# Will this change to a Trainium2 kernel pass its check?

The kernel runs 3 model parts in a row (ditl, mixerb, mamba370) on the 8 cores of one Trainium2 chip. It is written with Tile and Bass and kept as a source tree under src/, which a build step joins into one file. The check builds it, runs it in the instruction-level simulator with the race detector on, and compares the outputs with a reference. The source before the change passes.

## The change

~~~diff
--- a/src/ditl/attention.py
+++ b/src/ditl/attention.py
@@ -1,7 +1,7 @@
 from src.common import exchange
 from src.common.kit import ACT, ALU, AX, bf16, f32
 T_AT, A_AT = (1, 2, 4, 6), (3, 5, 7, 8)
-M_AT, C_AT, X_AT = (1, 2, 3, 5), (4, 6, 9, 10), (8, 12)
+M_AT, C_AT, X_AT = (1, 2, 3, 4), (7, 8, 11, 12), (10, 14)
 T_BANK = (4, 7)
 def scores(k, c, half):
     t, p = k.t, k.pe
@@ -14,8 +14,8 @@
         p.matmul(f32(k, u), lhsT=t.qT[hs, q0:q0 + 128], rhs=t.kT[hs, :], start=True, stop=True).then_inc(k.PE, 1)
     c.pe += 4
     c.scores = c.pe - 3
-def weigh(k, c, half, behind):
-    t, p, v, p0, a0, d0 = k.t, k.pe, k.dve, c.pe, c.act, c.dve
+def weigh(k, c, half, between, behind):
+    t, p, v, a0, d0 = k.t, k.pe, k.dve, c.act, c.dve
     g = lambda n: getattr(t, n + str(half))
     mx, sm, rc, mix, pr, pT = *(g(n) for n in ("mx", "sm", "rc", "mix")), t.pr, t.pT
     def maximum(u):
@@ -57,17 +57,21 @@
         k.pool.wait_ge(k.DVE, d0 + X_AT[i])
         exchange.scatter_tile(k, c, g("mixR")[:, i, :], mix[:, i, :], f"mix{half}{'ab'[i]}")
     for u in range(4):
+        maximum(u)
         exponential(u)
-    c.act = a0 + 4
+    c.act, c.dve = a0 + 4, d0 + 4
+    between(k, c)
     behind(k, c)
-    maximum(0), maximum(1), maximum(2), copied(0), maximum(3), copied(1), normalized(0), copied(2), copied(3), normalized(1)
+    p0 = c.pe
+    copied(0), copied(1), normalized(0), copied(2), copied(3), normalized(1)
     transposed(0), transposed(1), result(0), transposed(2), result(1), transposed(3), result(2), result(3)
-    c.pe, c.dve = p0 + 8, d0 + 12
+    c.pe, c.dve = p0 + 8, d0 + 14
     c.bank[0:4] = [(k.ACT, a0 + 1 + u) for u in range(4)]
-    c.bank[4], c.bank[7], c.bank[6] = (k.DVE, d0 + C_AT[2]), (k.DVE, d0 + C_AT[3]), (k.DVE, d0 + 12)
+    c.bank[4], c.bank[7], c.bank[6] = (k.DVE, d0 + C_AT[2]), (k.DVE, d0 + C_AT[3]), (k.DVE, d0 + 14)
 def prepare(k, c, half):
     t, p, v, a0, d0 = k.t, k.pe, k.dve, c.act, c.dve
     mx, sm = getattr(t, f"mx{half}"), getattr(t, f"sm{half}")
+    k.pe.wait_ge(k.ACT, c.qT0)
     scores(k, c, half)
     for u in range(4):
         v.wait_ge(k.PE, c.scores + u)
--- a/src/ditl/config.py
+++ b/src/ditl/config.py
@@ -4,8 +4,8 @@
 COND, BMA = 0, 8
 BQ, BK, BUP, BO, BDN, BMB = 0, 1, 2, 6, 14, 22
 GATE1, SHIFT2, SCALE2, GATE2 = 0, 8, 16, 24
-L_COND, L_X, L_WMA, L_WK, L_WQ, L_VB, L_PICK, L_WV, L_WMB, L_WO, L_WUP, L_WDN = 0, (1, 2, 3, 4), 5, 6, 7, 8, 9, 10, 11, 12, 13, 14
-ON_ACT = 3
+L_COND, L_X, L_WMA, L_WK, L_WQ, L_VB, L_WV, L_WMB, L_PICK, L_WO, L_WUP, L_WDN = 0, (1, 2, 3, 4), 5, 6, 7, 8, 9, 10, 11, 12, 13, 14
+ON_ACT = 5
 END = 15
 def rows(src, n=None):
     return src.rearrange("(n p) -> n p", p=128)
@@ -26,9 +26,9 @@
         [(t.wk[:], chunks(g("w_k")))],
         [(t.wq[:], chunks(g("w_q")))],
         vec + [(t.bv[:], rows(g("b_v")))],
-        [(t.pick[:, 16:32], t.id[:, bass.ds(pid * 16, 16)])],
         [(t.wv[:], chunks(g("w_v")))],
         [(t.wmB[:], wm[:, :, bass.ds(pid * 512 + 2048, 512)]), (t.vrowB2[:], rows(g("b_mod")[bass.ds(pid * 512 + 2048, 512)]))],
+        [(t.pick[:, 16:32], t.id[:, bass.ds(pid * 16, 16)])],
         [(t.wo[:], chunks(g("w_o")))],
         [(t.wup[:], chunks(g("w_up")))],
         [(t.wdn[:], chunks(g("w_down")))],
--- a/src/ditl/plan.py
+++ b/src/ditl/plan.py
@@ -10,7 +10,7 @@
     ("sg", [128, 8], F32), ("sc", [128, 8], BF16), ("mineA", [128, 2], F32), ("mA", [128, 8, 2], F32), ("mineB", [128, 4], F32), ("mB", [128, 8, 4], F32),
     ("g1", [128, 8], F32), ("st", [128, 4, 2, 6], F32), ("mv", [128, 4, 2], F32), ("ve", [128, 4], F32), ("rs", [128, 4], F32),
     ("mcols", [128, 6, 8], F32), ("mhl", [128, 2, 6, 8], BF16), ("mrows", [128, 6, 256], F32), ("pick", [128, 48], BF16),
-    ("qT", [128, 512], BF16), ("kT", [128, 512], BF16), ("val", [128, 4, 128], BF16),
+    ("bq8", [128, 1], F32), ("qT", [128, 512], BF16), ("kT", [128, 512], BF16), ("val", [128, 4, 128], BF16),
     ("pr", [128, 4, 512], BF16), ("pT", [128, 2, 2, 4, 128], BF16),
 ]
 def of_half(h):
--- a/src/ditl/qkv.py
+++ b/src/ditl/qkv.py
@@ -7,8 +7,10 @@
     k.dve.wait_ge(k.PE, at)
     k.dve.wait_ge(k.DVE, c.vcolB)
     k.dve.tensor_scalar(t.qT[:, half * 256:half * 256 + 256], f32(k, Q, 256), t.vcolB[:, cfg.BQ:cfg.BQ + 1], 0.125, ALU.add, ALU.mult).then_inc(k.DVE, 1)
-    c.dve = c.qT = c.dve + 1
-    c.bank[Q] = (k.DVE, c.dve)
+    k.dve.tensor_scalar(t.bq8[:], t.vcolB[:, cfg.BQ:cfg.BQ + 1], 0.125, None, ALU.mult).then_inc(k.DVE, 1)
+    c.qT, c.bq8 = c.dve + 1, c.dve + 2
+    c.dve += 2
+    c.bank[Q] = (k.DVE, c.qT)
 def keys_and_queries(k, c):
     t, p, p0, a0 = k.t, k.pe, c.pe, c.act
     p.wait_ge(*c.bank[K])
@@ -53,5 +55,9 @@
         mm = p.matmul(f32(k, Q, 256), lhsT=t.wq[:, kk, :], rhs=t.hT[:, kk, 0:256], start=kk == 0, stop=kk == 7)
     mm.then_inc(k.PE, 1)
     c.pe += 1
-    query_bias(k, c, 0, c.pe)
+    k.act.wait_ge(k.PE, c.pe)
+    k.act.wait_ge(k.DVE, c.bq8)
+    k.act.activation(t.qT[:, 0:256], f32(k, Q, 256), ACT.Identity, bias=t.bq8[:], scale=0.125).then_inc(k.ACT, 1)
+    c.act = c.qT0 = c.act + 1
+    c.bank[Q] = (k.ACT, c.act)
 
--- a/src/mixerb/token_mix.py
+++ b/src/mixerb/token_mix.py
@@ -24,18 +24,20 @@
         p.wait_ge(k.ACT, a0 + 1 + j)
         for i in range(2):
             for c0, n in PARTS:
-                mm = p.matmul(acc(i, c0, n), lhsT=wtd[:, j, i * 128:i * 128 + 128], rhs=t.tg[:, j, c0:c0 + n], start=False, stop=j == 2)
+                if j == 0:
+                    p.wait_ge(*c.bank[4 + 2 * i + (c0 > 0)])
+                mm = p.matmul(acc(i, c0, n), lhsT=wtd[:, j, i * 128:i * 128 + 128], rhs=t.tg[:, j, c0:c0 + n], start=j == 0, stop=j == 2)
             if j == 2 or i == 1:
                 mm.then_inc(k.PE, 1)
+    def residual():
+        p.wait_ge(x_arrival, exchange.ARRIVED)
+        for i in range(2):
+            for c0, n in PARTS:
+                q = c0 // 256
+                p.matmul(acc(i, c0, n), lhsT=t.id[:], rhs=tile(x, i)[:, q:q + n // 256, :], start=False, stop=False)
     wait(k, p, cfg.l_tok(b))
-    p.wait_ge(x_arrival, exchange.ARRIVED)
-    for i in range(2):
-        for c0, n in PARTS:
-            q = c0 // 256
-            p.wait_ge(*c.bank[4 + 2 * i + (c0 > 0)])
-            p.matmul(acc(i, c0, n), lhsT=t.id[:], rhs=tile(x, i)[:, q:q + n // 256, :], start=True, stop=False)
     p.wait_ge(getattr(k.X, f"th{b}"), exchange.ARRIVED)
-    up(0), up(1), up(2), down(0), down(1), down(2)
+    up(0), up(1), up(2), down(0), down(1), residual(), down(2)
     k.act.wait_ge(k.DVE, c.vcolM)
     for j in range(3):
         k.act.wait_ge(k.PE, p0 + UP_AT[j])
--- a/src/schedule.py
+++ b/src/schedule.py
@@ -25,16 +25,15 @@
     static = dcfg.loads(k, 0)
     k.at = stream.table([len(b) for b in static + mcfg.loads(k) + bcfg.loads(k, 0)])
     stream.issue(k, k.act, static, 0, dcfg.ON_ACT)
-    stream.issue(k, k.sp, static, dcfg.ON_ACT, dcfg.L_WMA)
     pid = k.sp.partition_id()
     bundles = dcfg.loads(k, pid) + mcfg.loads(k) + bcfg.loads(k, pid)
     def load(first, last, behind):
         k.sp.wait_ge(getattr(k.L, behind), LEFT)
         stream.issue(k, k.sp, bundles, first, last)
-    stream.issue(k, k.sp, bundles, dcfg.L_WMA, dcfg.L_PICK)
+    stream.issue(k, k.sp, bundles, dcfg.L_WMA, dcfg.L_WV)
     ditl_front(k, c)
     k.sp.wait_ge(k.DVE, c.ident)
-    load(dcfg.L_PICK, dcfg.L_WUP, "modA")
+    load(dcfg.L_WV, dcfg.L_WUP, "modA")
     load(dcfg.L_WUP, dcfg.END, "mix1b")
     ditl_back(k, c)
     k.sp.wait_ge(k.PE, c.mod_read)
@@ -81,26 +80,29 @@
     warm.spin(k, c, 2, 7)
     norm1.modulate(k, c)
     qkv.keys_and_queries(k, c)
-    mod.product(k, c, t.wmB, 4, dcfg.L_WMB, 7)
-    c.mod_read = c.pe
-    mod.columns(k, c, dcfg.L_WMB, t.vrowB2[:], t.vcolB[:, 22:26], 5)
-    k.dve.wait_ge(k.DVE, c.dve)
-    mod.send(k, c, t.mineB, t.mB, t.vcolB[:, dcfg.BMB:dcfg.BMB + 4], 7, c.mod_read, "modB")
     attention.scores(k, c, 1)
     qkv.values(k, c)
-    attention.weigh(k, c, 1, qkv.copy_values)
+    mod.product(k, c, t.wmB, 4, dcfg.L_WMB, 4)
+    c.mod_read = c.pe
+    attention.weigh(k, c, 1, second_modulation, qkv.copy_values)
+def second_modulation(k, c):
+    t = k.t
+    mod.columns(k, c, dcfg.L_WMB, t.vrowB2[:], t.vcolB[:, 22:26], 7)
+    k.dve.wait_ge(k.DVE, c.dve)
+    mod.send(k, c, t.mineB, t.mB, t.vcolB[:, dcfg.BMB:dcfg.BMB + 4], 4, c.mod_read, "modB")
 def ditl_back(k, c):
     bfold.constants(k, c)
+    warm.spin(k, c, 2, 5)
     oproj.own_rows(k, c, 1, 3)
     own = c.pe
+    mod.gathered(k, c)
     qkv.queries(k, c)
-    mod.gathered(k, c)
     mod.along_rows(k, c, mod.GATE1, 2)
     rows1 = (k.ACT, c.act)
     oproj.prepare(k, c, 1, 3, own, rows1)
     mod.along_rows(k, c, mod.SCALE2, 5)
-    warm.spin(k, c, 3, 7)
     oproj.emit(k, c, 1, 5, 3)
+    warm.spin(k, c, 3, 1)
     norm2.statistics(k, c, 1, 2)
     norm2.emit(k, c, 1, 2, 5)
     attention.prepare(k, c, 0)
@@ -117,10 +119,11 @@
     mlp.down(k, c, 1, 0, hid, (0, 1))
     mlp.down(k, c, 1, 1, hid, (4, 5))
     mfold.columns(k, c, 6)
-    mfold.token_rows(k, c, 0, 2)
     oproj.emit(k, c, 0, 7, 6)
     finish.emit(k, c, 1, 1)
     finish.send(k, c, 1)
+    mfold.token_rows(k, c, 0, 2)
+    warm.spin(k, c, 3, 4)
 def mixer(k, c):
     t = k.t
     x, sums, full, arrival = t.y01[:96, :], t.yss1[:96, :], t.y0f1, k.X.y01
@@ -133,17 +136,18 @@
             finish.prepare(k, c, 0)
             mfold.bias(k, c, 0, 5)
             mfold.gain(k, c, 0)
-            warm.spin(k, c, 6, 0)
+            warm.spin(k, c, 8, 0)
         else:
             mlp.down(k, c, 0, 0, c.hid0, (2, 3))
             bfold.vectors(k, c, 3)
             mfold.bias(k, c, 1, 5)
             mfold.gain(k, c, 1)
-            warm.spin(k, c, 4, 0)
         token_mix.emit(k, c, b, full, arrival)
         if b == 1:
             bfold.diagonals(k, c)
+        warm.spin(k, c, 7, 2)
         channel_norm.emit(k, c, b)
+        warm.spin(k, c, 2, 2)
         channel_mlp.emit(k, c, b)
         if b == 0:
             mlp.up(k, c, 0, (4, 5))
~~~

## Review

The diff replaces the VectorE query bias in queries() with a ScalarE activation that reads a new tile bq8, and it reorders value and modulation products. Which banks, counters and waits do keys_and_queries, values, copy_values and queries use in src/ditl/qkv.py?

~~~text
$ cat -n src/ditl/qkv.py | sed -n '1,60p'
1	from src.common.kit import ACT, ALU, f32
2	from src.common.stream import wait
3	from src.ditl import config as cfg
4	K, V, Q = 4, 5, 6
5	def query_bias(k, c, half, at):
6	    t = k.t
7	    k.dve.wait_ge(k.PE, at)
8	    k.dve.wait_ge(k.DVE, c.vcolB)
9	    k.dve.tensor_scalar(t.qT[:, half * 256:half * 256 + 256], f32(k, Q, 256), t.vcolB[:, cfg.BQ:cfg.BQ + 1], 0.125, ALU.add, ALU.mult).then_inc(k.DVE, 1)
10	    c.dve = c.qT = c.dve + 1
11	    c.bank[Q] = (k.DVE, c.dve)
12	def keys_and_queries(k, c):
13	    t, p, p0, a0 = k.t, k.pe, c.pe, c.act
14	    p.wait_ge(*c.bank[K])
15	    p.wait_ge(*c.bank[Q])
16	    wait(k, p, cfg.L_WK)
17	    wait(k, p, cfg.L_WQ)
18	    for kk in range(8):
19	        p.wait_ge(k.DVE, c.hT + kk)
20	        mk = p.matmul(f32(k, K), lhsT=t.wk[:, kk, :], rhs=t.hT[:, kk, :], start=kk == 0, stop=kk == 7)
21	        mq = p.matmul(f32(k, Q, 256), lhsT=t.wq[:, kk, :], rhs=t.hT[:, kk, 256:512], start=kk == 0, stop=kk == 7)
22	    mk.then_inc(k.PE, 1)
23	    mq.then_inc(k.PE, 1)
24	    k.act.wait_ge(k.PE, p0 + 1)
25	    k.act.wait_ge(k.DVE, c.vcolB)
26	    k.act.activation(t.kT[:], f32(k, K), ACT.Identity, bias=t.vcolB[:, cfg.BK:cfg.BK + 1]).then_inc(k.ACT, 1)
27	    c.pe, c.act = p0 + 2, a0 + 1
28	    c.kT = a0 + 1
29	    c.bank[K] = (k.ACT, a0 + 1)
30	    query_bias(k, c, 1, p0 + 2)
31	def values(k, c):
32	    t, p = k.t, k.pe
33	    p.wait_ge(*c.bank[V])
34	    wait(k, p, cfg.L_WV)
35	    wait(k, p, cfg.L_VB)
36	    for tt in range(4):
37	        out = f32(k, V)[:, tt * 128:tt * 128 + 128]
38	        p.matmul(out, lhsT=t.ones[0:1, :], rhs=t.bv[:], start=tt == 0, stop=False)
39	        for kk in range(8):
40	            mm = p.matmul(out, lhsT=t.hT[:, kk, tt * 128:tt * 128 + 128], rhs=t.wv[:, kk, :], start=False, stop=kk == 7 and tt == 3)
41	    mm.then_inc(k.PE, 1)
42	    c.pe = c.values = c.pe + 1
43	def copy_values(k, c):
44	    t = k.t
45	    k.act.wait_ge(k.PE, c.values)
46	    k.act.copy(t.val[:].rearrange("p t c -> p (t c)"), f32(k, V)).then_inc(k.ACT, 1)
47	    c.act = c.val = c.act + 1
48	    c.bank[V] = (k.ACT, c.act)
49	def queries(k, c):
50	    t, p = k.t, k.pe
51	    p.wait_ge(*c.bank[Q])
52	    for kk in range(8):
53	        mm = p.matmul(f32(k, Q, 256), lhsT=t.wq[:, kk, :], rhs=t.hT[:, kk, 0:256], start=kk == 0, stop=kk == 7)
54	    mm.then_inc(k.PE, 1)
55	    c.pe += 1
56	    query_bias(k, c, 0, c.pe)
~~~

Bank 5 holds the values until copy_values (lines 43 to 48), bank 6 is Q, and query_bias writes c.qT and c.bank[6]. The diff's schedule hunks move mod.product, mod.columns and mod.send among these. What order of engine work and loads does src/schedule.py give before the change, up to the start of ditl_back?

~~~text
$ cat -n src/schedule.py | sed -n '14,93p'
14	R2 = (max(end_of(R1), end_of(RM)), dplan.of_half(1) + dplan.of_half(0))
15	R3 = (end_of(R2), dplan.RESULT + mplan.WEIGHTS + bplan.WEIGHTS)
16	RB = (R2[0], bplan.ACTS)
17	REGIONS = [RA, RL, RT, R0, R1, RM, R2, R3, RB]
18	ARRIVALS = ["modA", "modB", "mix1a", "mix1b", "mix0a", "mix0b", "h21", "h20", "rs1a", "rs1b", "rs0a", "rs0b", "y01", "y00",
19	            "th0", "th1", "c0a", "c0b", "c1a", "c1b", "xn0", "xn1", "xT", "ba", "bb", "y2"]
20	GATES = ["modA", "mix1b", "h21", "th0"]
21	def emit(k):
22	    c = start_counts(k)
23	    c.wcu = [0, 0]
24	    t = k.t
25	    static = dcfg.loads(k, 0)
26	    k.at = stream.table([len(b) for b in static + mcfg.loads(k) + bcfg.loads(k, 0)])
27	    stream.issue(k, k.act, static, 0, dcfg.ON_ACT)
28	    stream.issue(k, k.sp, static, dcfg.ON_ACT, dcfg.L_WMA)
29	    pid = k.sp.partition_id()
30	    bundles = dcfg.loads(k, pid) + mcfg.loads(k) + bcfg.loads(k, pid)
31	    def load(first, last, behind):
32	        k.sp.wait_ge(getattr(k.L, behind), LEFT)
33	        stream.issue(k, k.sp, bundles, first, last)
34	    stream.issue(k, k.sp, bundles, dcfg.L_WMA, dcfg.L_PICK)
35	    ditl_front(k, c)
36	    k.sp.wait_ge(k.DVE, c.ident)
37	    load(dcfg.L_PICK, dcfg.L_WUP, "modA")
38	    load(dcfg.L_WUP, dcfg.END, "mix1b")
39	    ditl_back(k, c)
40	    k.sp.wait_ge(k.PE, c.mod_read)
41	    load(mcfg.FIRST, mcfg.l_down(0), "h21")
42	    x = mixer(k, c)
43	    load(mcfg.l_down(0), len(bundles), "th0")
44	    mamba(k, c, x)
45	    e = k.pool
46	    for n in ("y01", "y00", "xn1", "y2"):
47	        e.wait_ge(getattr(k.X, n), ARRIVED)
48	    e.wait_ge(k.sent, c.sent)
49	    e.wait_ge(k.DVE, c.dve)
50	    e.wait_ge(k.ACT, c.act)
51	    e.wait_ge(k.PE, c.pe)
52	    e.nop().then_inc(k.end, 1)
53	    stored = {"y0f1": "y01", "y0f0": "y00", "y1f": "xn1", "y2f": "y2"}
54	    done = {(getattr(k.X, x), ARRIVED): [getattr(t, n)[:]] for n, x in stored.items()}
55	    done[(k.end, 1)] = [getattr(t, n)[:] for n in vars(t) if n not in stored] + [k.banks[:]]
56	    return done
57	def ditl_front(k, c):
58	    t = k.t
59	    setup.first(k, c)
60	    setup.rest(k, c)
61	    mod.silu_cond(k, c)
62	    norm1.stats_on_act(k, c, 0)
63	    norm1.stats(k, c, 1)
64	    g = c.pool
65	    norm1.stats(k, c, 2)
66	    mod.product(k, c, t.wmA, 2, dcfg.L_WMA, 4)
67	    at = c.pe
68	    mod.columns(k, c, dcfg.L_WMA, t.vrowA2[:], t.vcolA[:, 8:10], 5)
69	    k.dve.wait_ge(k.DVE, c.dve)
70	    mod.send(k, c, t.mineA, t.mA, t.vcolA[:, dcfg.BMA:dcfg.BMA + 2], 4, at, "modA")
71	    norm1.scale(k, c, 0, g - 1, ALU.add)
72	    warm.spin(k, c, 2, 7)
73	    norm1.scale(k, c, 1, g)
74	    warm.spin(k, c, 2, 7)
75	    norm1.stats(k, c, 3)
76	    norm1.scale(k, c, 2, g + 1)
77	    warm.spin(k, c, 3, 7)
78	    norm1.scale(k, c, 3, g + 2)
79	    mod.columns(k, c, dcfg.L_VB, t.vrowB[:], t.vcolB[:, 0:22], 5)
80	    c.vcolB = c.dve
81	    warm.spin(k, c, 2, 7)
82	    norm1.modulate(k, c)
83	    qkv.keys_and_queries(k, c)
84	    mod.product(k, c, t.wmB, 4, dcfg.L_WMB, 7)
85	    c.mod_read = c.pe
86	    mod.columns(k, c, dcfg.L_WMB, t.vrowB2[:], t.vcolB[:, 22:26], 5)
87	    k.dve.wait_ge(k.DVE, c.dve)
88	    mod.send(k, c, t.mineB, t.mB, t.vcolB[:, dcfg.BMB:dcfg.BMB + 4], 7, c.mod_read, "modB")
89	    attention.scores(k, c, 1)
90	    qkv.values(k, c)
91	    attention.weigh(k, c, 1, qkv.copy_values)
92	def ditl_back(k, c):
93	    bfold.constants(k, c)
~~~

The qkv.py lines showed that c.bank entries guard banks 4, 5 and 6. The diff passes bank 4 to mod.product and bank 7 to mod.columns in a new second_modulation. Which banks do product, columns, send and gathered wait for and release in src/ditl/modulation.py?

~~~text
$ cat -n src/ditl/modulation.py | sed -n '1,75p'
1	from src.common import exchange
2	from src.common.kit import ACT, ALU, bf16, f32
3	from src.common.stream import wait
4	from src.ditl import config as cfg
5	def silu_cond(k, c):
6	    t, p0, a0, d0 = k.t, c.pe, c.act, c.dve
7	    wait(k, k.pe, cfg.L_COND)
8	    k.pe.wait_ge(k.DVE, c.ident)
9	    k.pe.transpose(bf16(k, 5, 8), t.vrowA[:], t.id[:8, :8]).then_inc(k.PE, 1)
10	    k.dve.wait_ge(k.PE, p0 + 1)
11	    k.dve.tensor_copy(t.vcolA[:, 0:8], bf16(k, 5, 8)).then_inc(k.DVE, 1)
12	    cond = t.vcolA[:, cfg.COND:cfg.COND + 8]
13	    k.act.wait_ge(k.DVE, d0 + 1)
14	    k.act.activation(t.sg[:], cond, ACT.Tanh, scale=0.5).then_inc(k.ACT, 1)
15	    k.dve.wait_ge(k.ACT, a0 + 1)
16	    k.dve.tensor_scalar(t.sg[:], t.sg[:], 0.5, 0.5, ALU.mult, ALU.add).then_inc(k.DVE, 1)
17	    k.dve.wait_ge(k.DVE, d0 + 2)
18	    k.dve.tensor_tensor(t.sc[:], t.sg[:], cond, ALU.mult).then_inc(k.DVE, 1)
19	    c.pe, c.act, c.dve = p0 + 1, a0 + 1, d0 + 3
20	    c.sc = d0 + 3
21	    c.bank[5] = (k.DVE, d0 + 1)
22	def columns(k, c, load, src, dst, bank):
23	    n = src.shape[0]
24	    wait(k, k.pe, load)
25	    k.pe.wait_ge(*c.bank[bank])
26	    k.pe.transpose(bf16(k, bank, n), src, k.t.id[:n, :n]).then_inc(k.PE, 1)
27	    k.dve.wait_ge(k.PE, c.pe + 1)
28	    k.dve.tensor_copy(dst, bf16(k, bank, n)).then_inc(k.DVE, 1)
29	    c.pe, c.dve = c.pe + 1, c.dve + 1
30	    c.bank[bank] = (k.DVE, c.dve)
31	def product(k, c, w, n, load, bank):
32	    wait(k, k.pe, load)
33	    k.pe.wait_ge(k.DVE, c.sc)
34	    k.pe.wait_ge(*c.bank[bank])
35	    for m in range(n):
36	        for kk in range(8):
37	            mm = k.pe.matmul(f32(k, bank)[:, m:m + 1], lhsT=w[:, kk, m * 128:m * 128 + 128], rhs=k.t.sc[:, kk:kk + 1], start=kk == 0, stop=kk == 7)
38	    mm.then_inc(k.PE, 1)
39	    c.pe += 1
40	def send(k, c, mine, every, bias, bank, at, name):
41	    n = mine.shape[1]
42	    k.dve.wait_ge(k.PE, at)
43	    k.dve.tensor_tensor(mine[:], f32(k, bank, n), bias, ALU.add).then_inc(k.DVE, 1)
44	    c.dve += 1
45	    c.bank[bank] = (k.DVE, c.dve)
46	    k.pool.wait_ge(k.DVE, c.dve)
47	    exchange.gather_slots(k, c, every[:], mine[:], name)
48	GATE1, GATE1_BIAS, SCALE2, SHIFT2, GATE2, GATE2_BIAS = range(6)
49	def gathered(k, c):
50	    t, v, d0 = k.t, k.dve, c.dve
51	    mB = t.mB[:].rearrange("p r n -> p (r n)")
52	    at = lambda j: mB[:, j:j + 8]
53	    v.wait_ge(k.X.modB, exchange.ARRIVED)
54	    v.wait_ge(k.DVE, c.vcolB)
55	    v.tensor_copy(t.mcols[:, GATE1, :], at(cfg.GATE1)).then_inc(k.DVE, 1)
56	    v.tensor_tensor(t.mcols[:, GATE1_BIAS, :], at(cfg.GATE1), t.vcolB[:, cfg.BO:cfg.BO + 8], ALU.mult).then_inc(k.DVE, 1)
57	    v.tensor_scalar(t.mcols[:, SCALE2, :], at(cfg.SCALE2), 1.0, None, ALU.add).then_inc(k.DVE, 1)
58	    v.tensor_copy(t.mcols[:, SHIFT2, :], at(cfg.SHIFT2)).then_inc(k.DVE, 1)
59	    v.tensor_copy(t.mcols[:, GATE2, :], at(cfg.GATE2)).then_inc(k.DVE, 1)
60	    v.tensor_tensor(t.mcols[:, GATE2_BIAS, :], at(cfg.GATE2), t.vcolB[:, cfg.BDN:cfg.BDN + 8], ALU.mult).then_inc(k.DVE, 1)
61	    v.wait_ge(k.DVE, d0 + 6)
62	    v.tensor_copy(t.mhl[:, 0], t.mcols[:]).then_inc(k.DVE, 1)
63	    v.wait_ge(k.DVE, d0 + 7)
64	    v.tensor_tensor(t.mhl[:, 1], t.mcols[:], t.mhl[:, 0], ALU.subtract).then_inc(k.DVE, 1)
65	    c.dve = c.mcols = d0 + 8
66	def along_rows(k, c, first, bank):
67	    t = k.t
68	    k.pe.wait_ge(k.DVE, c.mcols)
69	    k.pe.wait_ge(*c.bank[bank])
70	    for n in range(2):
71	        for f in range(2):
72	            at = n * 256 + f * 128
73	            for term in range(2):
74	                for q in range(4):
75	                    col = t.mhl[:, term, first + n, 2 * q + f:2 * q + f + 1]
~~~

Schedule lines 84 to 91 and modulation lines 22 to 47 showed that product waits on its bank without updating it, while columns and send release with k.DVE. After the change columns and send run inside weigh, using banks 7 and 4. Does attention's numbering of M_AT, C_AT, X_AT, T_AT and T_BANK stay true with them?

~~~text
$ cat -n src/ditl/attention.py | sed -n '1,80p'
1	from src.common import exchange
2	from src.common.kit import ACT, ALU, AX, bf16, f32
3	T_AT, A_AT = (1, 2, 4, 6), (3, 5, 7, 8)
4	M_AT, C_AT, X_AT = (1, 2, 3, 5), (4, 6, 9, 10), (8, 12)
5	T_BANK = (4, 7)
6	def scores(k, c, half):
7	    t, p = k.t, k.pe
8	    p.wait_ge(k.ACT, c.kT)
9	    p.wait_ge(k.DVE, c.qT)
10	    for u in range(4):
11	        i, hs = u // 2, slice(u % 2 * 64, u % 2 * 64 + 64)
12	        q0 = half * 256 + i * 128
13	        p.wait_ge(*c.bank[u])
14	        p.matmul(f32(k, u), lhsT=t.qT[hs, q0:q0 + 128], rhs=t.kT[hs, :], start=True, stop=True).then_inc(k.PE, 1)
15	    c.pe += 4
16	    c.scores = c.pe - 3
17	def weigh(k, c, half, behind):
18	    t, p, v, p0, a0, d0 = k.t, k.pe, k.dve, c.pe, c.act, c.dve
19	    g = lambda n: getattr(t, n + str(half))
20	    mx, sm, rc, mix, pr, pT = *(g(n) for n in ("mx", "sm", "rc", "mix")), t.pr, t.pT
21	    def maximum(u):
22	        v.wait_ge(k.PE, c.scores + u)
23	        v.tensor_reduce(mx[:, u:u + 1], f32(k, u), AX.X, ALU.max, negate=True).then_inc(k.DVE, 1)
24	    def exponential(u):
25	        k.act.wait_ge(k.DVE, d0 + M_AT[u])
26	        k.act.activation(pr[:, u, :], f32(k, u), ACT.Exp, bias=mx[:, u:u + 1], accum_out=sm[:, u:u + 1]).then_inc(k.ACT, 1)
27	    def transposed(u):
28	        p.wait_ge(k.ACT, a0 + 1 + u)
29	        p.wait_ge(*(c.bank[T_BANK[u]] if u < 2 else (k.DVE, d0 + C_AT[u - 2])))
30	        for kt in range(4):
31	            mm = p.transpose(bf16(k, T_BANK[u % 2])[:, kt * 128:kt * 128 + 128], pr[:, u, kt * 128:kt * 128 + 128], t.id[:])
32	        mm.then_inc(k.PE, 1)
33	    def copied(u):
34	        v.wait_ge(k.PE, p0 + T_AT[u])
35	        if u >= 2:
36	            v.wait_ge(k.PE, p0 + A_AT[u - 2])
37	        v.tensor_copy(pT[:, 0, u % 2].rearrange("p t c -> p (t c)"), bf16(k, T_BANK[u % 2], 512)).then_inc(k.DVE, 1)
38	    def result(u):
39	        if u == 0:
40	            p.wait_ge(k.ACT, c.val)
41	            p.wait_ge(*c.bank[6])
42	        p.wait_ge(k.DVE, d0 + C_AT[u])
43	        if u == 2:
44	            p.wait_ge(k.DVE, d0 + X_AT[0])
45	        hs = slice(u % 2 * 64, u % 2 * 64 + 64)
46	        for kt in range(4):
47	            mm = p.matmul(f32(k, 6)[:, u * 64:u * 64 + 64], lhsT=pT[:, 0, u % 2, kt, :], rhs=t.val[:, kt, hs], start=kt == 0, stop=kt == 3)
48	        mm.then_inc(k.PE, 1)
49	    def normalized(i):
50	        s = slice(2 * i, 2 * i + 2)
51	        v.wait_ge(k.ACT, a0 + 2 * i + 2)
52	        v.reciprocal(rc[:, s], sm[:, s]).then_inc(k.DVE, 1)
53	        v.wait_ge(k.DVE, d0 + X_AT[i] - 1)
54	        v.wait_ge(k.PE, p0 + A_AT[2 * i + 1])
55	        v.tensor_tensor(mix[:, i, :].rearrange("p (h e) -> p h e", h=2), f32(k, 6)[:, i * 128:i * 128 + 128].rearrange("p (h e) -> p h e", h=2),
56	                        rc[:, s].unsqueeze(2).to_broadcast([128, 2, 64]), ALU.mult).then_inc(k.DVE, 1)
57	        k.pool.wait_ge(k.DVE, d0 + X_AT[i])
58	        exchange.scatter_tile(k, c, g("mixR")[:, i, :], mix[:, i, :], f"mix{half}{'ab'[i]}")
59	    for u in range(4):
60	        exponential(u)
61	    c.act = a0 + 4
62	    behind(k, c)
63	    maximum(0), maximum(1), maximum(2), copied(0), maximum(3), copied(1), normalized(0), copied(2), copied(3), normalized(1)
64	    transposed(0), transposed(1), result(0), transposed(2), result(1), transposed(3), result(2), result(3)
65	    c.pe, c.dve = p0 + 8, d0 + 12
66	    c.bank[0:4] = [(k.ACT, a0 + 1 + u) for u in range(4)]
67	    c.bank[4], c.bank[7], c.bank[6] = (k.DVE, d0 + C_AT[2]), (k.DVE, d0 + C_AT[3]), (k.DVE, d0 + 12)
68	def prepare(k, c, half):
69	    t, p, v, a0, d0 = k.t, k.pe, k.dve, c.act, c.dve
70	    mx, sm = getattr(t, f"mx{half}"), getattr(t, f"sm{half}")
71	    scores(k, c, half)
72	    for u in range(4):
73	        v.wait_ge(k.PE, c.scores + u)
74	        v.tensor_reduce(mx[:, u:u + 1], f32(k, u), AX.X, ALU.max, negate=True).then_inc(k.DVE, 1)
75	        k.act.wait_ge(k.DVE, d0 + 1 + u)
76	        k.act.activation(t.pr[:, u, :], f32(k, u), ACT.Exp, bias=mx[:, u:u + 1], accum_out=sm[:, u:u + 1]).then_inc(k.ACT, 1)
77	        c.bank[u] = (k.ACT, a0 + 1 + u)
78	    c.act, c.dve = a0 + 4, d0 + 4
79	    c.early = (a0 + 1, c.pe + 1)
80	def transposes(k, c):
~~~

Modulation lines showed bank release by c.bank. The diff moves warm.spin and mfold.token_rows around in ditl_back and mixer, where bytes, banks and order could be at stake. What order and which bank arguments stand in schedule.py from ditl_back to the start of mamba?

~~~text
$ cat -n src/schedule.py | sed -n '92,165p'
92	def ditl_back(k, c):
93	    bfold.constants(k, c)
94	    oproj.own_rows(k, c, 1, 3)
95	    own = c.pe
96	    qkv.queries(k, c)
97	    mod.gathered(k, c)
98	    mod.along_rows(k, c, mod.GATE1, 2)
99	    rows1 = (k.ACT, c.act)
100	    oproj.prepare(k, c, 1, 3, own, rows1)
101	    mod.along_rows(k, c, mod.SCALE2, 5)
102	    warm.spin(k, c, 3, 7)
103	    oproj.emit(k, c, 1, 5, 3)
104	    norm2.statistics(k, c, 1, 2)
105	    norm2.emit(k, c, 1, 2, 5)
106	    attention.prepare(k, c, 0)
107	    oproj.own_rows(k, c, 0, 5)
108	    oproj.prepare(k, c, 0, 5, c.pe, rows1)
109	    mod.along_rows(k, c, mod.GATE2, 6)
110	    c.rows2 = (k.ACT, c.act)
111	    finish.prepare(k, c, 1)
112	    attention.transposes(k, c)
113	    warm.spin(k, c, 2, 5)
114	    mlp.up(k, c, 1, (2, 3))
115	    hid = c.hid
116	    attention.results(k, c, 0)
117	    mlp.down(k, c, 1, 0, hid, (0, 1))
118	    mlp.down(k, c, 1, 1, hid, (4, 5))
119	    mfold.columns(k, c, 6)
120	    mfold.token_rows(k, c, 0, 2)
121	    oproj.emit(k, c, 0, 7, 6)
122	    finish.emit(k, c, 1, 1)
123	    finish.send(k, c, 1)
124	def mixer(k, c):
125	    t = k.t
126	    x, sums, full, arrival = t.y01[:96, :], t.yss1[:96, :], t.y0f1, k.X.y01
127	    for b in mcfg.BLOCKS:
128	        if b == 0:
129	            norm2.statistics(k, c, 0, 2)
130	        token_norm.emit(k, c, b, x, sums, 3)
131	        if b == 0:
132	            norm2.emit(k, c, 0, 2, 7)
133	            finish.prepare(k, c, 0)
134	            mfold.bias(k, c, 0, 5)
135	            mfold.gain(k, c, 0)
136	            warm.spin(k, c, 6, 0)
137	        else:
138	            mlp.down(k, c, 0, 0, c.hid0, (2, 3))
139	            bfold.vectors(k, c, 3)
140	            mfold.bias(k, c, 1, 5)
141	            mfold.gain(k, c, 1)
142	            warm.spin(k, c, 4, 0)
143	        token_mix.emit(k, c, b, full, arrival)
144	        if b == 1:
145	            bfold.diagonals(k, c)
146	        channel_norm.emit(k, c, b)
147	        channel_mlp.emit(k, c, b)
148	        if b == 0:
149	            mlp.up(k, c, 0, (4, 5))
150	            c.hid0 = c.hid
151	            mfold.token_rows(k, c, 1, 2)
152	        else:
153	            mlp.down(k, c, 0, 1, c.hid0, (4, 5))
154	        channel_mlp.owner(k, c, b, 3)
155	        x, sums = getattr(t, f"xn{b}")[:], getattr(t, f"xss{b}")[:]
156	        full, arrival = (t.xA, t.y1f)[b], getattr(k.X, f"xn{b}")
157	        if b == 0:
158	            channel_mlp.send(k, c, b, full)
159	    return x
160	def mamba(k, c, x):
161	    t = k.t
162	    c.slot, c.turn = [0, 0], 0
163	    dve, act = (k.dve, k.dve.tensor_copy, k.DVE), (k.act, k.act.copy, k.ACT)
164	    rms.emit(k, c, x, t.xss1[:, 1:2], 3, 4)
165	    channel_mlp.send(k, c, 1, t.y1f)
~~~

Schedule lines showed that warm.spin is called with banks 7, 0 and others, and the diff adds calls on banks 1, 2, 4 and 5. Where in src/ are warm.spin and the slice c.bank[0:4] named?

~~~text
$ grep -rnE 'def spin|warm\.|c\.bank = |x_arrival|PARTS|c\.bank\[0:|def issue|def table|def wait\(|L_PICK|\.pick\b|c\.qT\b|ON_ACT' src
src/ditl/config.py:7:L_COND, L_X, L_WMA, L_WK, L_WQ, L_VB, L_PICK, L_WV, L_WMB, L_WO, L_WUP, L_WDN = 0, (1, 2, 3, 4), 5, 6, 7, 8, 9, 10, 11, 12, 13, 14
src/ditl/config.py:8:ON_ACT = 3
src/ditl/config.py:29:        [(t.pick[:, 16:32], t.id[:, bass.ds(pid * 16, 16)])],
src/ditl/attention.py:9:    p.wait_ge(k.DVE, c.qT)
src/ditl/attention.py:66:    c.bank[0:4] = [(k.ACT, a0 + 1 + u) for u in range(4)]
src/ditl/qkv.py:10:    c.dve = c.qT = c.dve + 1
src/ditl/oproj.py:8:    wait(k, p, cfg.L_PICK)
src/ditl/oproj.py:15:            mm = p.matmul(k.banks[32 * q:32 * q + 32, bank, :256], lhsT=t.pick[:, 16 - 16 * i:48 - 16 * i], rhs=t.x[:, 2 * half + i, q * 256:q * 256 + 256], start=i == 0, stop=i == 1)
src/mixerb/channel_mlp.py:6:PARTS = ((0, 512), (512, 256))
src/mixerb/channel_mlp.py:21:        for n, (c0, w) in enumerate(PARTS):
src/mixerb/channel_mlp.py:27:            for c0, w in PARTS:
src/mixerb/token_mix.py:6:PARTS = ((0, 512), (512, 256))
src/mixerb/token_mix.py:7:def emit(k, c, b, x, x_arrival):
src/mixerb/token_mix.py:19:            for c0, n in PARTS:
src/mixerb/token_mix.py:26:            for c0, n in PARTS:
src/mixerb/token_mix.py:31:    p.wait_ge(x_arrival, exchange.ARRIVED)
src/mixerb/token_mix.py:33:        for c0, n in PARTS:
src/schedule.py:27:    stream.issue(k, k.act, static, 0, dcfg.ON_ACT)
src/schedule.py:28:    stream.issue(k, k.sp, static, dcfg.ON_ACT, dcfg.L_WMA)
src/schedule.py:34:    stream.issue(k, k.sp, bundles, dcfg.L_WMA, dcfg.L_PICK)
src/schedule.py:37:    load(dcfg.L_PICK, dcfg.L_WUP, "modA")
src/schedule.py:72:    warm.spin(k, c, 2, 7)
src/schedule.py:74:    warm.spin(k, c, 2, 7)
src/schedule.py:77:    warm.spin(k, c, 3, 7)
src/schedule.py:81:    warm.spin(k, c, 2, 7)
src/schedule.py:102:    warm.spin(k, c, 3, 7)
src/schedule.py:113:    warm.spin(k, c, 2, 5)
src/schedule.py:136:            warm.spin(k, c, 6, 0)
src/schedule.py:142:            warm.spin(k, c, 4, 0)
src/schedule.py:171:    warm.spin(k, c, 8, 0)
src/schedule.py:201:    warm.spin(k, c, 4, 3)
src/common/warm.py:2:def spin(k, c, n, bank):
src/common/stream.py:4:def table(sizes):
src/common/stream.py:10:def issue(k, queue, bundles, first, last):
src/common/stream.py:18:def wait(k, engine, n):
src/common/setup.py:42:    v.memset(t.pick[:], 0.0).then_inc(k.DVE, 1)
~~~

Attention lines 17 to 67 and the grep let counts 1 to 14 and banks 4 and 7 follow one another with the change; token_mix PARTS and x_arrival are at lines 6, 7, 19, 26, 31 and 33. The hazards are residual ordering, placement of tg and bq8, spin banks and load semaphores. What does token_mix wait for before it writes tg and the banks?

~~~text
$ cat -n src/mixerb/token_mix.py | sed -n '1,75p'
1	from src.common import exchange
2	from src.common.kit import ACT, wide
3	from src.common.stream import wait
4	from src.mixerb import config as cfg
5	UP_AT = (1, 2, 3)
6	PARTS = ((0, 512), (512, 256))
7	def emit(k, c, b, x, x_arrival):
8	    t, p, p0, a0 = k.t, k.pe, c.pe, c.act
9	    wtu, wtd = getattr(t, f"wtu{b}"), getattr(t, f"wtd{b}")
10	    tile = lambda a, i: a[:].rearrange("p (q i) c -> p i q c", i=2)[:, i]
11	    acc = lambda i, c0, n: wide(k, 4 + 2 * i, 768)[:, c0:c0 + n]
12	    def up(j):
13	        if j < 2:
14	            p.wait_ge(*c.bank[2 * j])
15	            p.wait_ge(*c.bank[2 * j + 1])
16	        else:
17	            p.wait_ge(k.ACT, a0 + 1)
18	        for i in range(2):
19	            for c0, n in PARTS:
20	                q = c0 // 256
21	                mm = p.matmul(wide(k, 2 * (j % 2), 768)[:, c0:c0 + n], lhsT=wtu[:, i, j * 128:j * 128 + 128], rhs=tile(t.hA, i)[:, q:q + n // 256, :], start=i == 0, stop=i == 1)
22	        mm.then_inc(k.PE, 1)
23	    def down(j):
24	        p.wait_ge(k.ACT, a0 + 1 + j)
25	        for i in range(2):
26	            for c0, n in PARTS:
27	                mm = p.matmul(acc(i, c0, n), lhsT=wtd[:, j, i * 128:i * 128 + 128], rhs=t.tg[:, j, c0:c0 + n], start=False, stop=j == 2)
28	            if j == 2 or i == 1:
29	                mm.then_inc(k.PE, 1)
30	    wait(k, p, cfg.l_tok(b))
31	    p.wait_ge(x_arrival, exchange.ARRIVED)
32	    for i in range(2):
33	        for c0, n in PARTS:
34	            q = c0 // 256
35	            p.wait_ge(*c.bank[4 + 2 * i + (c0 > 0)])
36	            p.matmul(acc(i, c0, n), lhsT=t.id[:], rhs=tile(x, i)[:, q:q + n // 256, :], start=True, stop=False)
37	    p.wait_ge(getattr(k.X, f"th{b}"), exchange.ARRIVED)
38	    up(0), up(1), up(2), down(0), down(1), down(2)
39	    k.act.wait_ge(k.DVE, c.vcolM)
40	    for j in range(3):
41	        k.act.wait_ge(k.PE, p0 + UP_AT[j])
42	        col = cfg.PER_BLOCK * b + cfg.BTU + j
43	        k.act.activation(t.tg[:, j, :], wide(k, 2 * (j % 2), 768), ACT.Gelu_apprx_tanh, bias=t.vcolM[:, col:col + 1]).then_inc(k.ACT, 1)
44	    c.pe, c.act = p0 + 7, a0 + 3
45	    c.acc = p0 + 6
46	    c.bank[0] = c.bank[1] = (k.ACT, a0 + 3)
47	    c.bank[2] = c.bank[3] = (k.ACT, a0 + 2)
~~~

Token_mix lines 30 to 43 showed residual under x_arrival ahead of the th wait, and tg written by ScalarE after up; placement of tg was not shown. In which regions do bq8, tg and their neighbours lie, by the tile lists and region constants of src/?

~~~text
$ grep -rnE '^R[0-9ALTMB]+ =|^(ACTS|WEIGHTS|RESULT|HALF|[A-Z]+) = \[|def of_half|def end_of|def place|def size|\(f?"(tg|hA|qT|pr|sg|g1|mcols|ident|id|x|y0f1|y01|pick|mx|mixR|hT|th|xA|y1f|wtu|wmB|h2)[0-9]?"|offset|align|REGIONS' src
src/ditl/config.py:17:    x = [[(t.x[:, tt, :], g("x")[tt * 128:tt * 128 + 128, :])] for tt in TILES]
src/ditl/norm2.py:10:    ownernorm.scaled(k, c, g("x1")[:], g("nrs")[:], t.mrows[:, SCALE2, :], t.mrows[:, SHIFT2, :], g("h2c")[:], g("h2n")[:], bs)
src/ditl/norm2.py:22:    exchange.gather_slots(k, c, g("h2")[:], g("h2T")[:].rearrange("p j s -> p (j s)"), f"h2{half}")
src/ditl/plan.py:2:MODULATION = [("wmA", [128, 8, 256], BF16), ("wmB", [128, 8, 512], BF16)]
src/ditl/plan.py:3:WEIGHTS = [
src/ditl/plan.py:7:EARLY = [("x", [128, 4, 1024], BF16), ("xh", [128, 4, 1024], BF16), ("hT", [128, 8, 512], BF16)]
src/ditl/plan.py:8:SMALL = [
src/ditl/plan.py:10:    ("sg", [128, 8], F32), ("sc", [128, 8], BF16), ("mineA", [128, 2], F32), ("mA", [128, 8, 2], F32), ("mineB", [128, 4], F32), ("mB", [128, 8, 4], F32),
src/ditl/plan.py:11:    ("g1", [128, 8], F32), ("st", [128, 4, 2, 6], F32), ("mv", [128, 4, 2], F32), ("ve", [128, 4], F32), ("rs", [128, 4], F32),
src/ditl/plan.py:12:    ("mcols", [128, 6, 8], F32), ("mhl", [128, 2, 6, 8], BF16), ("mrows", [128, 6, 256], F32), ("pick", [128, 48], BF16),
src/ditl/plan.py:13:    ("qT", [128, 512], BF16), ("kT", [128, 512], BF16), ("val", [128, 4, 128], BF16),
src/ditl/plan.py:14:    ("pr", [128, 4, 512], BF16), ("pT", [128, 2, 2, 4, 128], BF16),
src/ditl/plan.py:16:def of_half(h):
src/ditl/plan.py:18:        ("mx", [128, 4], F32), ("sm", [128, 4], F32), ("rc", [128, 4], F32), ("mix", [128, 2, 128], BF16), ("mixR", [128, 2, 128], BF16),
src/ditl/plan.py:19:        ("mixT", [128, 8, 32], BF16), ("xb", [128, 256], F32), ("x1", [128, 256], F32), ("xb2", [128, 256], F32), ("nss", [128, 3], F32), ("nsq", [128, 256], BF16),
src/ditl/plan.py:21:        ("h2", [128, 8, 256], BF16), ("hid", [128, 4, 2, 128], BF16), ("part", [128, 2, 1024], BF16), ("recv", [128, 2, 1024], BF16),
src/ditl/plan.py:22:        ("x2", [128, 256], F32), ("y0", [128, 256], BF16), ("yss", [128, 3], F32))]
src/ditl/plan.py:23:RESULT = [("y0f1", [128, 8, 256], BF16), ("y0f0", [128, 8, 256], BF16)]
src/ditl/finish.py:15:    v.tensor_tensor(g("x2")[:], f32(k, bank, 256), t.mrows[:, GATE2, :], ALU.mult).then_inc(k.DVE, 1)
src/ditl/finish.py:17:    v.scalar_tensor_tensor(g("y0")[:], g("x2")[:], 1.0, g("xb2")[:], ALU.mult, ALU.add, accum_out=g("yss")[:, 0:1]).then_inc(k.DVE, 1)
src/ditl/attention.py:20:    mx, sm, rc, mix, pr, pT = *(g(n) for n in ("mx", "sm", "rc", "mix")), t.pr, t.pT
src/ditl/attention.py:58:        exchange.scatter_tile(k, c, g("mixR")[:, i, :], mix[:, i, :], f"mix{half}{'ab'[i]}")
src/ditl/attention.py:113:        exchange.scatter_tile(k, c, g("mixR")[:, i, :], g("mix")[:, i, :], f"mix{half}{'ab'[i]}")
src/ditl/oproj.py:33:        p.transpose(bf16(k, bt)[:, i * 128:i * 128 + 128], g("mixR")[:, i, :], t.id[:]).then_inc(k.PE, 1)
src/ditl/oproj.py:44:    v.tensor_tensor(g("x1")[:], f32(k, bo, 256), t.mrows[:, GATE1, :], ALU.mult).then_inc(k.DVE, 1)
src/ditl/oproj.py:46:    v.scalar_tensor_tensor(g("x1")[:], g("x1")[:], 1.0, g("xb")[:], ALU.mult, ALU.add, accum_out=g("nss")[:, 0:1]).then_inc(k.DVE, 1)
src/ditl/oproj.py:48:    ownernorm.squares(k, c, g("x1")[:], g("nss"), g("nsq")[:])
src/main.py:23:    with arena.open_arena(nc, schedule.REGIONS) as (t, banks):
src/mixerb/plan.py:4:        ("wtu", [128, 2, 384], BF16), ("wtd", [128, 3, 256], BF16), ("wcu", [128, 6, 384], BF16), ("wcd", [128, 3, 768], BF16),
src/mixerb/plan.py:9:ROWS = [("trow", [1, 4, 768], BF16)]
src/mixerb/plan.py:10:ACTS = [
src/mixerb/plan.py:11:    ("tsq", [96, 256], BF16), ("tmid", [96, 256], F32), ("th", [96, 256], BF16), ("hA", [128, 6, 256], BF16), ("xA", [128, 6, 256], BF16), ("tg", [128, 3, 768], BF16), ("x1b", [128, 2, 768], BF16),
src/mixerb/plan.py:13:    ("y1f", [128, 6, 256], BF16),
src/schedule.py:8:RA = (0, dplan.MODULATION)
src/schedule.py:9:RL = (0, bplan.LATE)
src/schedule.py:10:RT = (6144, mplan.ROWS)
src/schedule.py:11:R0 = (end_of(RA), setup.REGION + dplan.WEIGHTS + dplan.SMALL)
src/schedule.py:12:R1 = (end_of(R0), dplan.EARLY)
src/schedule.py:13:RM = (end_of(R0), mplan.ACTS)
src/schedule.py:14:R2 = (max(end_of(R1), end_of(RM)), dplan.of_half(1) + dplan.of_half(0))
(61 lines in all)
~~~

The lists showed SMALL, to which the diff adds bq8, in R0, whose end places R1, RM, R2 and R3, and tg over EARLY through RM; offsets and capacity were not shown. How do src/common files set region ends, load semaphores with their waits, and warm.spin's bank waits?

~~~text
$ grep -rnE 'def (spin|table|issue|wait|end_of|open_arena|start_counts|layout|place)|matmul|sizes|k\.at\b|queue|bundle|c\.bank|bank|align|offset|nbytes|prod\(|% |// |for n in|L\.|k\.L|then_inc\(s' src/common
src/common/ownersum.py:2:def emit(k, c, recv, arrivals, value, quarters, bank, bias=None):
src/common/ownersum.py:4:    p.wait_ge(*c.bank[bank])
src/common/ownersum.py:5:    out = lambda q: k.banks[32 * q:32 * q + 32, bank, :256]
src/common/ownersum.py:8:            k.pe.matmul(out(q), lhsT=k.t.ones[0:1, 0:32], rhs=bias[0:1, q * 256:q * 256 + 256], start=True, stop=False)
src/common/ownersum.py:12:            mm = p.matmul(out(q), lhsT=k.t.sel[:, 16 - 16 * i:48 - 16 * i], rhs=recv[:, i, q * 256:q * 256 + 256], start=i == 0 and bias is None, stop=i == 1)
src/common/warm.py:2:def spin(k, c, n, bank):
src/common/warm.py:3:    k.pe.wait_ge(*c.bank[bank])
src/common/warm.py:6:        k.pe.matmul(f32(k, bank), lhsT=k.t.id[:], rhs=k.t.ones[:].unsqueeze(1).to_broadcast([128, 4, 128]), start=True, stop=True)
src/common/kit.py:6:def open_kit(tc, ins, t, banks, arrivals, gates):
src/common/kit.py:8:    k = SimpleNamespace(tc=tc, nc=nc, ins=ins, t=t, banks=banks, pe=nc.tensor, act=nc.scalar, dve=nc.vector, pool=nc.gpsimd, sp=nc.sync)
src/common/kit.py:9:    for n in ("PE", "ACT", "DVE", "POOL"):
src/common/kit.py:11:    k.X = SimpleNamespace(**{n: tc.alloc_semaphore("x_" + n, fresh=True) for n in arrivals})
src/common/kit.py:12:    k.L = SimpleNamespace(**{n: tc.alloc_semaphore("l_" + n) for n in gates})
src/common/kit.py:14:def start_counts(k):
src/common/kit.py:15:    return SimpleNamespace(pe=0, act=0, dve=0, pool=0, sent=0, bank=[(k.PE, 0)] * 8, rs=[0] * 8)
src/common/kit.py:17:    return k.banks[:p, b, :n]
src/common/kit.py:19:    return k.banks[:p, b, :].bitcast(BF16)[:, :n]
src/common/kit.py:21:    return k.banks[:, b:b + 2, :].rearrange("p b c -> p (b c)")[:, :n]
src/common/arena.py:11:    return -(-n // 32) * 32
src/common/arena.py:12:def end_of(region):
src/common/arena.py:20:        setattr(t, name, nc.alloc_sbuf_tensor_at(name, list(shape), dtype, offset=ORIGIN + at))
src/common/arena.py:23:def open_arena(nc, regions):
src/common/arena.py:24:    with nc.sbuf_tensor("arena", [128, LIMIT - ORIGIN - 64], mybir.dt.uint8) as _, nc.psum_tensor("banks", [128, 8, 512], F32) as banks:
src/common/arena.py:28:        yield t, banks
src/common/stream.py:4:def table(sizes):
src/common/stream.py:6:    for n, m in enumerate(sizes):
src/common/stream.py:7:        total[n % RING] += 16 * m
src/common/stream.py:8:        out.append((n % RING, total[n % RING]))
src/common/stream.py:10:def issue(k, queue, bundles, first, last):
src/common/stream.py:11:    for n in range(first, last):
src/common/stream.py:12:        slot, value = k.at[n]
src/common/stream.py:13:        mine = 16 * len(bundles[n])
src/common/stream.py:15:            queue.wait_ge(k.ld[slot], value - mine)
src/common/stream.py:16:        for dst, src in bundles[n]:
src/common/stream.py:17:            queue.dma_start(out=dst, in_=src).then_inc(k.ld[slot], 16)
src/common/stream.py:18:def wait(k, engine, n):
src/common/stream.py:19:    slot, value = k.at[n]
src/common/ownernorm.py:9:def stats(k, c, sums, var, rs, fold, bank):
src/common/ownernorm.py:11:    ps = f32(k, bank, 3, n)
src/common/ownernorm.py:12:    p.wait_ge(*c.bank[bank])
(49 lines in all)
~~~

Stream lines 4 to 19 give each ring slot a cumulative table, spin waits c.bank and records nothing, and arena line 11 rounds to 32 bytes, so bq8 likely takes 32; capacity was not shown. Which sizes and limits bear on whether it fits?

~~~text
$ grep -rnE '\("[a-zA-Z0-9]+", \[[0-9]|LIMIT.* = |ORIGIN.* = |RING = |^[A-Z]+ = \[$|for n, s, d in|import.*fold|h2T|def constants' src
src/ditl/norm2.py:18:    k.act.copy(g("h2T")[:].rearrange("p (q f) s -> p f q s", f=2), bf16(k, bt, 256).rearrange("p (f q s) -> p f q s", f=2, q=4)).then_inc(k.ACT, 1)
src/ditl/norm2.py:22:    exchange.gather_slots(k, c, g("h2")[:], g("h2T")[:].rearrange("p j s -> p (j s)"), f"h2{half}")
src/ditl/plan.py:2:MODULATION = [("wmA", [128, 8, 256], BF16), ("wmB", [128, 8, 512], BF16)]
src/ditl/plan.py:3:WEIGHTS = [
src/ditl/plan.py:4:    ("wq", [128, 8, 128], BF16), ("wk", [128, 8, 128], BF16),
src/ditl/plan.py:5:    ("wv", [128, 8, 128], BF16), ("wo", [128, 8, 1024], BF16), ("wup", [128, 8, 512], BF16), ("wdn", [128, 4, 1024], BF16),
src/ditl/plan.py:7:EARLY = [("x", [128, 4, 1024], BF16), ("xh", [128, 4, 1024], BF16), ("hT", [128, 8, 512], BF16)]
src/ditl/plan.py:8:SMALL = [
src/ditl/plan.py:9:    ("vrowA", [8, 128], BF16), ("vrowA2", [2, 128], BF16), ("vrowB", [22, 128], BF16), ("vrowB2", [4, 128], BF16), ("bv", [1, 128], BF16), ("vcolA", [128, 10], F32), ("vcolB", [128, 26], F32),
src/ditl/plan.py:10:    ("sg", [128, 8], F32), ("sc", [128, 8], BF16), ("mineA", [128, 2], F32), ("mA", [128, 8, 2], F32), ("mineB", [128, 4], F32), ("mB", [128, 8, 4], F32),
src/ditl/plan.py:11:    ("g1", [128, 8], F32), ("st", [128, 4, 2, 6], F32), ("mv", [128, 4, 2], F32), ("ve", [128, 4], F32), ("rs", [128, 4], F32),
src/ditl/plan.py:12:    ("mcols", [128, 6, 8], F32), ("mhl", [128, 2, 6, 8], BF16), ("mrows", [128, 6, 256], F32), ("pick", [128, 48], BF16),
src/ditl/plan.py:13:    ("qT", [128, 512], BF16), ("kT", [128, 512], BF16), ("val", [128, 4, 128], BF16),
src/ditl/plan.py:14:    ("pr", [128, 4, 512], BF16), ("pT", [128, 2, 2, 4, 128], BF16),
src/ditl/plan.py:17:    return [(n + str(h), s, d) for n, s, d in (
src/ditl/plan.py:18:        ("mx", [128, 4], F32), ("sm", [128, 4], F32), ("rc", [128, 4], F32), ("mix", [128, 2, 128], BF16), ("mixR", [128, 2, 128], BF16),
src/ditl/plan.py:19:        ("mixT", [128, 8, 32], BF16), ("xb", [128, 256], F32), ("x1", [128, 256], F32), ("xb2", [128, 256], F32), ("nss", [128, 3], F32), ("nsq", [128, 256], BF16),
src/ditl/plan.py:20:        ("nvar", [128, 1], F32), ("nrs", [128, 1], F32), ("h2c", [128, 256], F32), ("h2n", [128, 256], BF16), ("h2T", [128, 8, 32], BF16),
src/ditl/plan.py:21:        ("h2", [128, 8, 256], BF16), ("hid", [128, 4, 2, 128], BF16), ("part", [128, 2, 1024], BF16), ("recv", [128, 2, 1024], BF16),
src/ditl/plan.py:22:        ("x2", [128, 256], F32), ("y0", [128, 256], BF16), ("yss", [128, 3], F32))]
src/ditl/plan.py:23:RESULT = [("y0f1", [128, 8, 256], BF16), ("y0f0", [128, 8, 256], BF16)]
src/mixerb/plan.py:3:    return [(n + str(b), s, d) for n, s, d in (
src/mixerb/plan.py:4:        ("wtu", [128, 2, 384], BF16), ("wtd", [128, 3, 256], BF16), ("wcu", [128, 6, 384], BF16), ("wcd", [128, 3, 768], BF16),
src/mixerb/plan.py:5:        ("bcd", [1, 768], BF16), ("bcb", [128, 6], BF16), ("bupf", [128, 3], F32),
src/mixerb/plan.py:6:        ("tvar", [96, 1], F32), ("trs", [96, 1], F32), ("cst", [128, 2, 3, 6], F32),
src/mixerb/plan.py:7:        ("cmv", [128, 2, 2], F32), ("cve", [128, 2], F32), ("crs", [128, 2], F32), ("xn", [96, 256], BF16), ("xss", [96, 3], F32))]
src/mixerb/plan.py:8:WEIGHTS = of_block(0) + of_block(1) + [("vrowM", [40, 128], BF16), ("vcolM", [128, 40], F32), ("tgb", [96, 4, 256], BF16)]
src/mixerb/plan.py:9:ROWS = [("trow", [1, 4, 768], BF16)]
src/mixerb/plan.py:10:ACTS = [
src/mixerb/plan.py:11:    ("tsq", [96, 256], BF16), ("tmid", [96, 256], F32), ("th", [96, 256], BF16), ("hA", [128, 6, 256], BF16), ("xA", [128, 6, 256], BF16), ("tg", [128, 3, 768], BF16), ("x1b", [128, 2, 768], BF16),
src/mixerb/plan.py:12:    ("cxh", [128, 2, 768], BF16), ("chT", [128, 6, 2, 128], BF16), ("chid", [128, 2, 3, 128], BF16), ("cpart", [128, 2, 768], BF16), ("crecv", [128, 2, 768], BF16),
src/mixerb/plan.py:13:    ("y1f", [128, 6, 256], BF16),
src/schedule.py:6:from src.mamba370 import config as bcfg, conv, decay, fold as bfold, gate, link, mix, out as bout, plan as bplan, rms
src/schedule.py:7:from src.mixerb import channel_mlp, channel_norm, config as mcfg, fold as mfold, plan as mplan, token_mix, token_norm
src/common/arena.py:5:ORIGIN, LIMIT = 16512, 229344
src/common/arena.py:24:    with nc.sbuf_tensor("arena", [128, LIMIT - ORIGIN - 64], mybir.dt.uint8) as _, nc.psum_tensor("banks", [128, 8, 512], F32) as banks:
src/common/stream.py:1:RING = 14
src/common/setup.py:2:REGION = [
src/common/setup.py:3:    ("one", [128, 128], F32), ("id32", [128, 128], F32), ("id", [128, 128], BF16), ("i8", [128, 128], BF16),
src/common/setup.py:4:    ("ones", [128, 128], BF16), ("sel", [128, 48], BF16), ("fold32", [128, 32], F32),
(55 lines in all)
~~~

Those lines gave a LIMIT of 229344, an ORIGIN of 16512 and RING of 14, but bplan.WEIGHTS and LATE sizes were not printed, so capacity stays open. M_AT, C_AT and X_AT changed, and spins rely on c.bank: where else in src/ are those tuples read and each bank released?

~~~text
$ grep -rnE '[MCX]_AT\[?[a-z]? ?-?|c\.bank\[[^]]*\](, c\.bank\[[^]]*\])* =' src
src/ditl/norm1.py:44:    c.bank[n] = (k.ACT, c.act)
src/ditl/norm2.py:20:    c.bank[bt] = (k.ACT, c.act)
src/ditl/finish.py:19:    c.bank[bank] = (k.DVE, d0 + 1)
src/ditl/attention.py:4:M_AT, C_AT, X_AT = (1, 2, 3, 5), (4, 6, 9, 10), (8, 12)
src/ditl/attention.py:25:        k.act.wait_ge(k.DVE, d0 + M_AT[u])
src/ditl/attention.py:29:        p.wait_ge(*(c.bank[T_BANK[u]] if u < 2 else (k.DVE, d0 + C_AT[u - 2])))
src/ditl/attention.py:42:        p.wait_ge(k.DVE, d0 + C_AT[u])
src/ditl/attention.py:44:            p.wait_ge(k.DVE, d0 + X_AT[0])
src/ditl/attention.py:53:        v.wait_ge(k.DVE, d0 + X_AT[i] - 1)
src/ditl/attention.py:57:        k.pool.wait_ge(k.DVE, d0 + X_AT[i])
src/ditl/attention.py:66:    c.bank[0:4] = [(k.ACT, a0 + 1 + u) for u in range(4)]
src/ditl/attention.py:67:    c.bank[4], c.bank[7], c.bank[6] = (k.DVE, d0 + C_AT[2]), (k.DVE, d0 + C_AT[3]), (k.DVE, d0 + 12)
src/ditl/attention.py:77:        c.bank[u] = (k.ACT, a0 + 1 + u)
src/ditl/attention.py:115:    c.bank[6] = (k.DVE, c.dve)
src/ditl/qkv.py:11:    c.bank[Q] = (k.DVE, c.dve)
src/ditl/qkv.py:29:    c.bank[K] = (k.ACT, a0 + 1)
src/ditl/qkv.py:48:    c.bank[V] = (k.ACT, c.act)
src/ditl/modulation.py:21:    c.bank[5] = (k.DVE, d0 + 1)
src/ditl/modulation.py:30:    c.bank[bank] = (k.DVE, c.dve)
src/ditl/modulation.py:45:    c.bank[bank] = (k.DVE, c.dve)
src/ditl/modulation.py:82:    c.bank[bank] = (k.ACT, c.act)
src/ditl/oproj.py:24:    c.bank[bank] = (k.DVE, c.dve)
src/ditl/oproj.py:49:    c.bank[bt], c.bank[bo] = (k.ACT, a0 + 2), (k.DVE, d0 + 1)
src/mixerb/channel_mlp.py:55:            c.bank[0], c.bank[1] = (k.ACT, c.chT[0][0]), (k.DVE, c.chT[0][1])
src/mixerb/channel_mlp.py:56:            c.bank[2], c.bank[3] = (k.ACT, a0 + 4), (k.DVE, d0 + 1)
src/mixerb/channel_mlp.py:61:    c.bank[4], c.bank[5] = (k.ACT, a0 + 7), (k.ACT, a0 + 8)
src/mixerb/channel_mlp.py:68:    c.bank[bank] = (k.DVE, c.dve)
src/mixerb/fold.py:17:    c.bank[bank] = (k.DVE, d0 + 1)
src/mixerb/fold.py:30:    c.bank[bank] = (k.ACT, c.act)
src/mixerb/fold.py:45:    c.bank[bank] = (k.DVE, c.dve)
src/mixerb/channel_norm.py:3:N_AT, C_AT = (10, 15), 14
src/mixerb/channel_norm.py:39:    c.chT = [(a0 + 3, d0 + C_AT), None]
src/mixerb/channel_norm.py:40:    c.bank[4] = c.bank[5] = (k.ACT, a0 + 1)
src/mixerb/channel_norm.py:41:    c.bank[6] = c.bank[7] = (k.ACT, a0 + 2)
src/mixerb/token_mix.py:46:    c.bank[0] = c.bank[1] = (k.ACT, a0 + 3)
src/mixerb/token_mix.py:47:    c.bank[2] = c.bank[3] = (k.ACT, a0 + 2)
src/common/ownernorm.py:30:    c.bank[bank] = (k.DVE, d0 + 1)
src/mamba370/mix.py:17:    c.bank[bank] = (k.DVE, c.dve)
src/mamba370/mix.py:37:    c.bank[bank] = (k.DVE, d0 + 1)
src/mamba370/link.py:15:    c.bank[bank] = (k.DVE, c.dve)
(50 lines in all)
~~~

The printed part of that list showed attention using these tuples up to line 67, and channel_norm lines 39 to 41 releasing banks 4 to 7 while setting c.chT; banks 0 to 3 are released in channel_mlp lines 55 and 56. Which banks does channel_norm release, and does it use token_mix's x, across the added spins on bank 2?

~~~text
$ cat -n src/mixerb/channel_norm.py | sed -n '1,45p'
1	from src.common.kit import ACT, ALU, bf16, wide
2	from src.mixerb import config as cfg
3	N_AT, C_AT = (10, 15), 14
4	def emit(k, c, b):
5	    t, v, a0, d0, g0 = k.t, k.dve, c.act, c.dve, c.pool
6	    cst, cmv, cve, crs = (getattr(t, n + str(b)) for n in ("cst", "cmv", "cve", "crs"))
7	    btd = lambda i: t.vcolM[:, cfg.PER_BLOCK * b + cfg.BTD + i:cfg.PER_BLOCK * b + cfg.BTD + i + 1]
8	    acc = lambda i: wide(k, 4 + 2 * i, 768)
9	    def sums(i):
10	        v.wait_ge(k.PE, c.acc + i)
11	        for s in range(3):
12	            v.bn_stats(cst[:, i, s, :], acc(i)[:, s * 256:s * 256 + 256]).then_inc(k.DVE, 1)
13	    def joined(i, d):
14	        v.wait_ge(k.DVE, d)
15	        v.bn_aggr(cmv[:, i, :], cst[:, i].rearrange("p s f -> p (s f)")).then_inc(k.DVE, 1)
16	        v.wait_ge(k.DVE, d + 1)
17	        v.tensor_scalar(cve[:, i:i + 1], cmv[:, i, 1:2], cfg.EPS, None, ALU.add).then_inc(k.DVE, 1)
18	        v.tensor_tensor(cmv[:, i, 0:1], cmv[:, i, 0:1], btd(i), ALU.add).then_inc(k.DVE, 1)
19	        k.pool.wait_ge(k.DVE, d + 2)
20	        k.pool.tensor_tensor(crs[:, i:i + 1], cve[:, i:i + 1], t.mhalf[:, 0:1], ALU.pow).then_inc(k.POOL, 1)
21	    def normalized(i):
22	        v.wait_ge(k.POOL, g0 + 1 + i)
23	        v.wait_ge(k.ACT, a0 + 1 + i)
24	        v.wait_ge(k.DVE, d0 + (6, 13)[i])
25	        v.tensor_scalar(t.cxh[:, i, :], t.x1b[:, i, :], cmv[:, i, 0:1], crs[:, i:i + 1], ALU.subtract, ALU.mult).then_inc(k.DVE, 1)
26	    sums(0)
27	    joined(0, d0 + 3)
28	    sums(1)
29	    normalized(0)
30	    joined(1, d0 + 10)
31	    for i in range(2):
32	        k.act.wait_ge(k.DVE, d0 + (3, 9)[i])
33	        k.act.activation(t.x1b[:, i, :], acc(i), ACT.Identity, bias=btd(i)).then_inc(k.ACT, 1)
34	    transposed(k, c, 0, d0 + N_AT[0])
35	    copied(k, c, 0)
36	    normalized(1)
37	    c.act, c.dve, c.pool = a0 + 3, d0 + 15, g0 + 2
38	    c.x1b = a0 + 1
39	    c.chT = [(a0 + 3, d0 + C_AT), None]
40	    c.bank[4] = c.bank[5] = (k.ACT, a0 + 1)
41	    c.bank[6] = c.bank[7] = (k.ACT, a0 + 2)
42	def transposed(k, c, i, at):
43	    t, p = k.t, k.pe
44	    p.wait_ge(k.DVE, at)
45	    for half in range(2):
~~~

Channel_norm lines 34 to 45 showed transposed(0) issued on TensorE, banks 4 to 7 released and no read of x, but its target bank lies past line 45, so those lines did not settle bank 2. Open are that bank, the mlp release of bank 4, arena capacity, and LATE against wmB. Does the check agree that the changed kernel passes?

## Verdict

1. second_modulation runs inside weigh. VectorE then counts maxima 1 to 4, columns 5, send 6, copies 7 and 8, normalized(0) 9 and 10, copies 11 and 12, normalized(1) 13 and 14, matching the new tuples and d0 + 14. p0 is taken after the columns transpose, so T_AT and A_AT hold.
2. The product waits on bank 4, released by kT (qkv.py:29). Columns use bank 7, leaving the values in bank 5. modulation.py:30 and 45 then set the waits of transposed(1) and transposed(0) (attention.py:29).
3. Query half 0, computed second, moves to ScalarE. It waits for its product and bq8; its scores wait for qT0 as well as qT. The formula is equal, since the bias is prescaled by 0.125.
4. Loads: RING is 14, so bundles 0 to 13 have separate slots, and PICK stays behind the ident wait.
5. The residual follows down(1). down(0) takes the bank waits and start; down(2) stops and keeps counts 6 and 7. The residual keeps its arrival wait.
6. warm.py:3 waits for the recorded release. On bank 2 that is token_mix.py:47; channel_mlp.py:56 later releases bank 2 by its own counts, and the second transposes likely follow the spin.
7. Open: the target bank past channel_norm.py:45, the mlp release of bank 4 before spin(3, 4), LATE over wmB, and capacity for bq8, likely 32 bytes. These weigh most, but each likely holds.

Forecast: passes.

## The check

~~~text
tile_stack_ditl_mixerb_mamba370.py: 37 modules, 1641 lines
Relative error of output 0 in the simulator: 2.310e-03
Relative error of output 1 in the simulator: 5.215e-03
Relative error of output 2 in the simulator: 6.860e-03
1 passed
~~~

## What the pass rests on

The check printed 1 passed, with relative errors of 2.310e-03, 5.215e-03 and 6.860e-03, so the verdict held; it does not show which choice carries the safety. This patch puts the columns transpose back on bank 5. Does the choice of bank 7 in second_modulation guard the values that copy_values has yet to read?

Bank 7 keeps the second modulation's transpose away from the values, which lie in bank 5 until copy_values reads them on ScalarE behind the four exponentials. During second_modulation c.bank[5] still names the earlier VectorE release for vcolB, since copy_values records its own only later. With bank 5, TensorE would write the transpose over the head of the values without waiting for that ScalarE read, so the two accesses should have no order and the values could be spoilt.

~~~diff
--- a/src/schedule.py
+++ b/src/schedule.py
@@ -87,7 +87,7 @@
     attention.weigh(k, c, 1, second_modulation, qkv.copy_values)
 def second_modulation(k, c):
     t = k.t
-    mod.columns(k, c, dcfg.L_WMB, t.vrowB2[:], t.vcolB[:, 22:26], 7)
+    mod.columns(k, c, dcfg.L_WMB, t.vrowB2[:], t.vcolB[:, 22:26], 5)
     k.dve.wait_ge(k.DVE, c.dve)
     mod.send(k, c, t.mineB, t.mB, t.vcolB[:, dcfg.BMB:dcfg.BMB + 4], 4, c.mod_read, "modB")
 def ditl_back(k, c):
~~~

A data race: the race detector likely reports RaceCondition on PSUM bank 5 between the TensorE transpose in modulation.py line 26 and the ScalarE copy in qkv.py line 48.

~~~text
tile_stack_ditl_mixerb_mamba370.py: 37 modules, 1641 lines
E   concourse.bass_interp.WorkerRaceCondition: Worker process crashed during simulation: 1 (exit code 1), 2 (exit code 1), 3 (exit code 1), 4 (exit code 1), 5 (exit code 1), 6 (exit code 1), 7 (exit code 1), 8 (exit code 1)
E   Worker 1 raised bass_rust.PsumBankConflict: PSUM bank conflict (core 0): Activation READ(banks) and the earlier PE WRITE(banks) both use PSUM bank 5, partitions 0-31, and nothing orders them: the earlier instruction is PE instruction #149 and engine Activation is only synchronized with PE instructions through #116. Two engines may not access one 2048-byte PSUM bank within the same 32-partition quadrant at the same time, reads included and whether or not their bytes overlap (here partitions 0-127 on PE and 0-127 on Activation): the bank is one single-ported RAM per partition and the hardware does not arbitrate. On trn2 the NEFF runs to completion and NRT reports TRAINIUM_NC_ERROR_TYPE_PSUM_COLLISION (NRT_EXEC_COMPLETED_WITH_ERR, code 1004), a colliding read can return corrupted data and a colliding Activation or DVE write is mostly dropped; measured for every pairing of a PE write, an Activation read or write and a DVE read or write in one block, clean across quadrants and across banks. Order the two with a semaphore wait, or put them on different banks. (neuron-cc's scheduler fen
E   Prior Instruction I-640 :  PE Matmult wait:S[count_dve]>=40 out=[dt.bfloat16@banks_set+5120:[[8192, 128], [1, 4]]] in=[dt.bfloat16@timed_kernel/id_101_set:[[128, 4], [1, 4]], dt.bfloat16@timed_kernel/vrowB2_124_set:[[128, 4], [1, 128]]] start_tensor_calc=True stop_tensor_calc=True is_transpose=True tile_size=(32, 128) tile_position=(0, 0)  update:S[count_pe]++1 layer=timed_kernel
E   Current Instruction I-649 : ACT TensorCopy wait:S[count_pe]>=15 out=[dt.bfloat16@timed_kernel/val_146_set:[[512, 128], [1, 512]]] in=[dt.float32@banks_set+2560:[[4096, 128], [1, 512]]]  update:S[count_act]++1 layer=timed_kernel
E   Prior WRITE AP: PhysicalAccessPattern(ap=[[8192, 128], [1, 4]], offset=5120, dtype=dt.bfloat16, dynamic_ap_info=None, memref='banks', memsetref='banks_set', shape_register=None, bass_ap=None)
E   Current READ AP: PhysicalAccessPattern(ap=[[4096, 128], [1, 512]], offset=2560, dtype=dt.float32, dynamic_ap_info=None, memref='banks', memsetref='banks_set', shape_register=None, bass_ap=None)
E   Prior Instruction Traceback:
E     File "test_sim_stack_ditl_mixerb_mamba370.py", line 1161, in test_tile_stack_ditl_mixerb_mamba370
E       _rtest()
E     File "test_sim_stack_ditl_mixerb_mamba370.py", line 867, in test_tile_stack_ditl_mixerb_mamba370
E       _ret = tile_stack_ditl_mixerb_mamba370_kernel(tc, ins, outs)
E     File "src/main.py:28, in tile_stack_ditl_mixerb_mamba370_kernel
E       done.update(schedule__emit(k))
E     File "src/schedule.py:34, in schedule__emit
E       schedule__ditl_front(k, c)
E     File "src/schedule.py:87, in schedule__ditl_front
E       ditl_attention__weigh(k, c, 1, schedule__second_modulation, ditl_qkv__copy_values)
E     File "src/ditl/attention.py:63, in ditl_attention__weigh
E       between(k, c)
E     File "src/schedule.py:90, in schedule__second_modulation
E       ditl_modulation__columns(k, c, ditl_config__L_WMB, t.vrowB2[:], t.vcolB[:, 22:26], 5)
E     File "src/ditl/modulation.py:26, in ditl_modulation__columns
E       k.pe.transpose(common_kit__bf16(k, bank, n), src, k.t.id[:n, :n]).then_inc(k.PE, 1)
E   Current Instruction Traceback:
E     File "test_sim_stack_ditl_mixerb_mamba370.py", line 1161, in test_tile_stack_ditl_mixerb_mamba370
E       _rtest()
E     File "test_sim_stack_ditl_mixerb_mamba370.py", line 867, in test_tile_stack_ditl_mixerb_mamba370
E       _ret = tile_stack_ditl_mixerb_mamba370_kernel(tc, ins, outs)
E     File "src/main.py:28, in tile_stack_ditl_mixerb_mamba370_kernel
E       done.update(schedule__emit(k))
E     File "src/schedule.py:34, in schedule__emit
E       schedule__ditl_front(k, c)
E     File "src/schedule.py:87, in schedule__ditl_front
E       ditl_attention__weigh(k, c, 1, schedule__second_modulation, ditl_qkv__copy_values)
E     File "src/ditl/attention.py:64, in ditl_attention__weigh
E       behind(k, c)
E     File "src/ditl/qkv.py:48, in ditl_qkv__copy_values
E       k.act.copy(t.val[:].rearrange("p t c -> p (t c)"), common_kit__f32(k, ditl_qkv__V)).then_inc(k.ACT, 1)
E   (The other workers' errors are in this exception's `raised`, and on stderr.)
1 failed
~~~

## Why

In the changed src/schedule.py, second_modulation transposes vrowB2 into bank 7, while the values written by qkv.values stay in bank 5 until copy_values reads them on ScalarE. c.bank[5] then still names an earlier VectorE release, because copy_values records its own afterwards. The run with bank 7 passed; with that bank alone set to 5, the check stopped on bank 5: the copy waited for count_pe 15, and Activation was synchronized with PE only through #116, before transpose #149. The runs do not isolate the change's other parts, such as bq8, qT0 or the moved residual.

The try's forecast slipped on the error's name: PsumBankConflict, not RaceCondition.

In these runs the kernel held when this transpose stayed off a bank holding values not yet copied, and failed when it shared that bank unordered with their copy.

Read before the verdict: src/ditl/qkv.py:1-60, src/schedule.py:14-93, src/ditl/modulation.py:1-75, src/ditl/attention.py:1-80, src/schedule.py:92-165, src/mixerb/token_mix.py:1-75, src/mixerb/channel_norm.py:1-45.
